# Will this change to a Trainium2 kernel pass its check?

The kernel runs 3 model parts in a row (internvit, dcn, santa) on the 8 cores of one Trainium2 chip. It is written with Tile and Bass and kept as a source tree under src/, which a build step joins into one file. The check builds it, runs it in the instruction-level simulator with the race detector on, and compares the outputs with a reference. The source before the change passes.

## The change

~~~diff
--- a/src/common/exchange.py
+++ b/src/common/exchange.py
@@ -1,8 +1,6 @@
 from contextlib import contextmanager
 from src.common.rank import CORES, GROUP
 from src.common.routes import Route, arms
-def pieces(chunks):
-    return range(chunks // 2), range(chunks // 2, chunks)
 class Exchange:
     def __init__(self, tc):
         self.tc, self.cc, self.left = tc, None, None
@@ -28,10 +26,6 @@
         self.cc.wait_inc(sem, inc, acquire=[out])
     def gather(self, out, mine, pattern="R p f -> S p R f"):
         self._broadcast(out, mine, repeat=pattern)
-    def gather_piece(self, out, mine, piece):
-        at = pieces(mine.shape[1])[piece]
-        chunks = slice(at.start, at.stop)
-        self.gather(out[:, :, chunks, :], mine[:, chunks, :], "R p c t -> S p R c t")
     def scatter(self, out, mine, pattern="R p S f -> S p R f"):
         self._broadcast(out, mine, rearrange=pattern)
     def swap(self, landing, mine, slots=False):
--- a/src/common/rows.py
+++ b/src/common/rows.py
@@ -5,12 +5,12 @@
 def blocks(n):
     return [slice(i, min(i + 32, n)) for i in range(0, n, 32)]
 class Far:
-    def __init__(self, name, rows, width, start=0, gap=0):
-        self.name, self.rows, self.width, self.start, self.gap, self.tensor = name, rows, width, start, gap, None
+    def __init__(self, name, rows, width, start=0):
+        self.name, self.rows, self.width, self.start, self.tensor = name, rows, width, start, None
     def __call__(self, env):
         if self.tensor is None:
-            self.tensor = env.nc.dram_tensor(f"{self.name}_far", [self.rows, self.width + self.gap], BF16)
-        return self.tensor[:, : self.width]
+            self.tensor = env.nc.dram_tensor(f"{self.name}_far", [self.rows, self.width], BF16)
+        return self.tensor[:, :]
     def store(self, env, out):
         env.nc.sync.dma_start(out=out[self.start : self.start + self.rows, :], in_=self(env))
 class FarRows:
--- a/src/dcn/first.py
+++ b/src/dcn/first.py
@@ -1,6 +1,6 @@
 from src.common import evac
-from src.common.exchange import pieces
 from src.common.kinds import ALU, ds
+from src.common.matmul import accumulate
 def fold(env, name):
     for i in (0, 1):
         top = env.sb[f"{name}_{i}"]
@@ -17,19 +17,23 @@
     return ap.rearrange("p (q h) t -> p q (h t)", h=2)
 def bias_plus_one(env):
     env.nc.vector.tensor_scalar(env.sb["dcn_bc0p1"][:], env.vectors.cols("dcn_b_c0"), 1.0, None, ALU.add)
-class Columns:
-    def __init__(self, env, weight, m, ring):
-        self.env, self.weight, self.m, self.ps = env, weight, m, ring.next([128, 8, 64])
-    def multiply(self, piece):
-        for c in pieces(8)[piece]:
-            lhsT = self.env.stream.chunk(self.weight, c)[:, self.m * 128 : (self.m + 1) * 128]
-            self.env.nc.tensor.matmul(self.ps[:], lhsT, self.env.sb["dcn_xT"][:, :, c, :], start=c == 0, stop=c == 7)
-def deep(env, group):
-    for out in for_both(env, "dcn_hid1", group.m):
-        evac.relu(env.nc, "act", out, by_pairs(group.ps[:]), env.vectors.col("dcn_b_d1", group.m))
-def cross(env, group):
-    sb, m = env.sb, group.m
-    for out in for_both(env, "dcn_x1", m):
-        bias, own = sb["dcn_bc0p1"][:, m : m + 1], by_pairs(sb["dcn_own"][:, m])
-        env.nc.vector.scalar_tensor_tensor(out, by_pairs(group.ps[:]), bias, own, ALU.add, ALU.mult)
+def columns(env, weight, m, ring):
+    nc, sb = env.nc, env.sb
+    ps = ring.next([128, 8, 64])
+    first = accumulate(nc, ps[:], [(env.stream.chunk(weight, c)[:, m * 128 : (m + 1) * 128], sb["dcn_xT"][:, :, c, :]) for c in range(8)])
+    if m == 0:
+        env.order.mark(weight, first)
+    return ps
+def deep(env, ring):
+    for m in (0, 1):
+        ps = columns(env, "dcn_wd1", m, ring)
+        for out in for_both(env, "dcn_hid1", m):
+            evac.relu(env.nc, "act", out, by_pairs(ps[:]), env.vectors.col("dcn_b_d1", m))
+def cross(env, ring):
+    nc, sb = env.nc, env.sb
+    for m in (0, 1):
+        ps = columns(env, "dcn_wc0", m, ring)
+        for out in for_both(env, "dcn_x1", m):
+            bias, own = sb["dcn_bc0p1"][:, m : m + 1], by_pairs(sb["dcn_own"][:, m])
+            nc.vector.scalar_tensor_tensor(out, by_pairs(ps[:]), bias, own, ALU.add, ALU.mult)
 
--- a/src/dcn/flow.py
+++ b/src/dcn/flow.py
@@ -6,15 +6,11 @@
 from src.santa.config import MINE
 def columns(env):
     ring, sb = env.banks.ring("dcn"), env.sb
-    groups = {w: [first.Columns(env, w, m, ring) for m in (0, 1)] for w in ("dcn_wd1", "dcn_wc0")}
-    for group in groups["dcn_wd1"] + groups["dcn_wc0"]:
-        group.multiply(0)
     first.own_columns(env)
-    for w, empty, name in (("dcn_wd1", first.deep, "hid1"), ("dcn_wc0", first.cross, "x1")):
-        for group in groups[w]:
-            group.multiply(1)
-            empty(env, group)
-        env.exchange.scatter(sb[f"dcn_{name}r"][:], sb[f"dcn_{name}"][:])
+    first.deep(env, ring)
+    env.exchange.scatter(sb["dcn_hid1r"][:], sb["dcn_hid1"][:])
+    first.cross(env, ring)
+    env.exchange.scatter(sb["dcn_x1r"][:], sb["dcn_x1"][:])
     back.finish_second(env)
     y0 = results.FirstHalfOfY0(env)
     for q in (0, 1):
--- a/src/internvit/back.py
+++ b/src/internvit/back.py
@@ -1,26 +1,23 @@
 from src.common import warm
-from src.common.exchange import pieces
 from src.common.tables import LN_EXP
 from src.internvit import finish, mlp
-from src.internvit.config import CHUNKS
 from src.internvit.front import Project
 def send_part(env, half):
     env.exchange.scatter(env.sb[f"iv_recv{half}"][:], env.sb[f"iv_part{half}"][:].rearrange("p s n t -> p s (n t)"))
 def first_half(env):
     banks = env.banks.ids("iv_mlp")
     second, up = Project(env, 1, env.banks.ring("iv_second")), mlp.Up(env, 0, banks)
-    first, second_piece = pieces(CHUNKS)
-    for m in range(4):
-        up.multiply(m, first)
+    up.multiply(0, range(0, 4))
     second.project(0)
     second.project(1)
-    up.multiply(0, second_piece)
+    up.multiply(0, range(4, 8))
     second.center()
-    up.multiply(1, second_piece)
+    up.multiply(1, range(0, 5))
     second.send()
+    up.multiply(1, range(5, 8))
     for m in range(4):
         if m > 1:
-            up.multiply(m, second_piece)
+            up.multiply(m)
         up.gelu(m)
     mlp.down(env, 0, banks[5:] + banks[:5])
     send_part(env, 0)
@@ -29,8 +26,7 @@
     mlp.up(env, 1, banks[1:])
     env.tables.use(LN_EXP)
     finish.scale(env, 0, finish.total(env, 0, env.banks.ring("iv_small")))
-    for piece in (0, 1):
-        env.exchange.gather_piece(env.sb["dcn_xT"][:], env.sb["iv_yT0"][:], piece)
+    env.exchange.gather(env.sb["dcn_xT"][:], env.sb["iv_yT0"][:], "R p c t -> S p R c t")
     mlp.down(env, 1, banks)
     send_part(env, 1)
     warm.keep(env, banks[2], 5, env.sb["iv_hid1_0"][:])
--- a/src/internvit/front.py
+++ b/src/internvit/front.py
@@ -11,14 +11,9 @@
         self.norm = proj.Norm(self.env, self.half, self.ring)
         self.norm.center()
     def send(self):
+        self.norm.scale()
         sb, half = self.env.sb, self.half
-        full, mine = sb[f"iv_h2all{half}"][:], sb[f"iv_h2{half}"][:]
-        self.norm.scale()
-        if half == 0:
-            for piece in (0, 1):
-                self.env.exchange.gather_piece(full, mine, piece)
-        else:
-            self.env.exchange.gather(full, mine, "R p c t -> S p R c t")
+        self.env.exchange.gather(sb[f"iv_h2all{half}"][:], sb[f"iv_h2{half}"][:], "R p c t -> S p R c t")
         proj.keep(self.env, half, self.ps)
 def vectors(env, ring):
     for page in (0, 1):
--- a/src/results.py
+++ b/src/results.py
@@ -3,7 +3,7 @@
 from src.common.rows import Far, FarRows, PairedRows
 from src.common.tokens import CUTS
 from src.santa.config import PAIR
-FAR = {"y0_1": Far("y0_1", 512, 1024, 512), "y1": Far("y1", 512, 2048, gap=32), "y2": Far("y2", 192, 2048)}
+FAR = {"y0_1": Far("y0_1", 512, 1024, 512), "y1": Far("y1", 512, 2048), "y2": Far("y2", 192, 2048)}
 Y0 = (PairedRows("y0_0", 1024), FarRows(FAR["y0_1"], 1024, CUTS[1]))
 Y1 = FarRows(FAR["y1"], 1024, CUTS[0], rows=128, split=True)
 Y2 = [FarRows(FAR["y2"], 512, [(0, PAIR, 0)], rows=PAIR, split=True, part=i, parts=2, at=64 * i) for i in (0, 1)]
@@ -22,9 +22,8 @@
         for _, rank in arms(self.env.tc, (ENG.SP,)):
             if rank == 0:
                 Y0[0].store(self.env, self.env.outs[0], CUTS[0], slice(slots[0], slots[-1] + 1))
-def send_y1(env):
+def turn_y1(env):
     env.nc.scalar.copy(Y1.mine(env), Y1.turn(env, env.banks.ring("y1"), env.sb["dcn_y1"]))
-    send(env, Y1)
 def send_second_half_of_y0(env):
     env.nc.scalar.copy(Y0[1].mine(env), Y0[1].turn(env, env.banks.ring("y0_1"), env.sb["iv_yT1"]))
     send(env, Y0[1])
--- a/src/santa/flow.py
+++ b/src/santa/flow.py
@@ -6,10 +6,10 @@
 from src.santa.config import MINE, OTHERS
 def tokens(env, y0, dcn, deep):
     halves = [(slice(4 * g, 4 * g + 4), ps) for g, ps in enumerate(deep)]
-    for piece, (chunks, ps) in enumerate(halves):
+    for chunks, ps in halves:
         dcn.join(MINE, chunks, ps)
-        norm.gain(env, chunks)
-        env.exchange.gather_piece(env.sb["sa_hall"][:], env.sb["sa_x"][:], piece)
+    norm.gain(env)
+    env.exchange.gather(env.sb["sa_hall"][:], env.sb["sa_x"][:], "R p c t -> S p R c t")
     env.stream.enter("sa_norm", depth=8, after=["sa_hall"])
     statistics = norm.Statistics(env, env.banks.ring("sa_small"))
     y0.turn()
@@ -29,14 +29,15 @@
         if i == 0:
             spread.combine()
     y0.store(range(4))
+    results.turn_y1(env)
     return spread
 def perceptron(env, spread):
     sb, banks = env.sb, env.banks.ids("sa_up")
+    results.send(env, results.Y1)
     warm.keep(env, env.banks.ids("sa_warm")[0], 16, sb["sa_wup_0"][:, 0, 0:512])
     env.tables.use(GELU)
     first = mlp.FirstUnits(env, banks[:3])
     spread.spread(env.banks.ring("sa_spread"))
-    results.send_y1(env)
     first.finish()
     mlp.up(env, banks[3:] + banks[:3], range(3, 8))
     results.store_far(env, "y1", env.outs[1])
--- a/src/santa/mlp.py
+++ b/src/santa/mlp.py
@@ -1,6 +1,6 @@
 from src.common import evac
-from src.common.exchange import pieces
 from src.common.kinds import ALU
+from src.common.matmul import accumulate
 from src.common.pipeline import Group
 from src.santa.config import HALF, PAIR, SENT
 ALL = slice(None)
@@ -9,7 +9,7 @@
     def __init__(self, env, m):
         sb, self.env, self.nc, self.m = env.sb, env, env.nc, m
         hall, cols = sb["sa_hall"], slice(m * 128, (m + 1) * 128)
-        self.pairs = [[(env.stream.chunk("sa_wup", HALF * h + c)[:, cols], hall[:, h::2, c, :]) for h in (0, 1) for c in piece] for piece in pieces(HALF)]
+        self.pairs = [(env.stream.chunk("sa_wup", HALF * h + c)[:, cols], hall[:, h::2, c, :]) for h in (0, 1) for c in range(HALF)]
         self.out, self.pre, self.coef = sb[f"sa_hid_{m}"][:], sb[f"sa_pre_{m}"][:], sb["sa_coef"][:, m]
     def coefs(self, ps):
         b_up = self.env.vectors.col("santa_b_up", self.m)
@@ -25,18 +25,15 @@
     def __init__(self, env, banks):
         self.units = [Unit(env, m) for m in range(len(banks))]
         self.ps = [env.banks.take(b, Unit.shape) for b in banks]
-        for piece in (0, 1):
-            for unit, ps in zip(self.units, self.ps):
-                last = len(unit.pairs[piece]) - 1
-                for i, (lhsT, rhs) in enumerate(unit.pairs[piece]):
-                    env.nc.tensor.matmul(ps[:], lhsT, rhs, start=piece == i == 0, stop=piece == 1 and i == last)
+        for unit, ps in zip(self.units, self.ps):
+            accumulate(env.nc, ps[:], unit.pairs)
     def finish(self):
         for unit, ps in zip(self.units, self.ps):
             for step in (unit.coefs, unit.center, unit.scale, unit.gelu):
                 step(ps[:])
 def up(env, banks, units):
     sb, units = env.sb, [Unit(env, m) for m in units]
-    groups = [Group(u.shape, [(ALL, u.pairs[0] + u.pairs[1])], "act", u.gelu, u.out, (u.coefs, u.center, u.scale), [u.pre]) for u in units]
+    groups = [Group(u.shape, [(ALL, u.pairs)], "act", u.gelu, u.out, (u.coefs, u.center, u.scale), [u.pre]) for u in units]
     vectors = [env.vectors.page("santa_b_up"), sb["sa_total"][:], sb["sa_inv"][:]]
     weights = [sb[f"sa_wup_{c}"][:] for c in range(2 * HALF)]
     env.pipeline.run("sa_up", groups, banks, weights + [sb["sa_hall"][:]], [sb["sa_coef"][:]], vectors)
--- a/src/santa/norm.py
+++ b/src/santa/norm.py
@@ -8,10 +8,10 @@
 def prepare(env):
     for i, name in enumerate(("g_m", "b_m")):
         env.nc.vector.tensor_copy(env.sb["sa_x"][:, :, PAIR + i], env.vectors.cols(f"santa_{name}"))
-def gain(env, chunks):
-    g = repeat(repeat(env.vectors.cols("santa_g_m")[:, chunks], 2, 2), 3, OWN)
-    out = env.sb["sa_x"][:, chunks, 0:PAIR].rearrange("p m (s t) -> p m s t", s=2)
-    env.nc.vector.tensor_mul(out, tokens(env, chunks), g)
+def gain(env):
+    g = repeat(repeat(env.vectors.cols("santa_g_m"), 2, 2), 3, OWN)
+    out = env.sb["sa_x"][:, :, 0:PAIR].rearrange("p m (s t) -> p m s t", s=2)
+    env.nc.vector.tensor_mul(out, tokens(env), g)
 class Statistics:
     def __init__(self, env, ring):
         self.env, self.nc, self.sb = env, env.nc, env.sb
--- a/src/schedule.py
+++ b/src/schedule.py
@@ -52,16 +52,16 @@
 def layers(env):
     sb, meet = env.sb, env.exchange.open
     units, steps = front.keys_and_values(env)
-    with meet([sb[n][:] for n in ("iv_mixr0", "iv_h2all0", "iv_mixr1")], 4, "first"):
+    with meet([sb[n][:] for n in ("iv_mixr0", "iv_mixr1", "iv_h2all0")], 3, "first"):
         folds = [lambda: dcn_first.fold(env, "dcn_wd1"), lambda: dcn_first.fold(env, "dcn_wc0"), lambda: dcn_first.bias_plus_one(env)]
         front.attention(env, units, steps, folds)
     with meet([sb[n][:] for n in ("iv_h2all1", "iv_recv0")], 2, "second"):
         back.first_half(env)
-    with meet([sb[n][:] for n in ("dcn_xT", "iv_recv1", "dcn_hid1r", "dcn_x1r")], 5, "third"):
+    with meet([sb[n][:] for n in ("dcn_xT", "iv_recv1", "dcn_hid1r", "dcn_x1r")], 4, "third"):
         back.second_half(env)
         y0 = dcn_flow.columns(env)
     env.order.mark("third left", env.exchange.left)
-    with meet([sb[n][:] for n in ("dcn_hid2s", "dcn_statsr", "sa_hall", "sa_statsr")] + [results.FAR["y0_1"](env)], 6, "fourth"):
+    with meet([sb[n][:] for n in ("dcn_hid2s", "dcn_statsr", "sa_hall", "sa_statsr")] + [results.FAR["y0_1"](env)], 5, "fourth"):
         spread = sa_flow.tokens(env, y0, *dcn_flow.tokens(env))
     with meet([sb[n][:] for n in ("sa_recv0", "sa_recv1")] + [results.FAR[n](env) for n in ("y1", "y2")], 5, "fifth"):
         sa_flow.perceptron(env, spread)
~~~

## Review

The diff removes the two-piece gathers and alters the counts given to exchange.open, from 4 to 3, 5 to 4 and 6 to 5, and moves the send of Y1. How does Exchange in src/common/exchange.py count its collectives, which semaphores do they increment, and what happens at open and close?

~~~text
$ cat -n src/common/exchange.py | sed -n '1,60p'
1	from contextlib import contextmanager
2	from src.common.rank import CORES, GROUP
3	from src.common.routes import Route, arms
4	def pieces(chunks):
5	    return range(chunks // 2), range(chunks // 2, chunks)
6	class Exchange:
7	    def __init__(self, tc):
8	        self.tc, self.cc, self.left = tc, None, None
9	    @contextmanager
10	    def open(self, landing, transfers, stream):
11	        with self.tc.collective(replica_groups=GROUP, shared_outs=landing, sems=transfers + 1, stream=stream) as self.cc:
12	            self.used, self.sources, self.counted = 0, [], 0
13	            yield
14	            assert self.used == transfers, (self.used, transfers)
15	            if len(self.sources) > self.counted:
16	                self.leave()
17	    def leave(self):
18	        new, self.counted = self.sources[self.counted :], len(self.sources)
19	        inc = len(new) * self.tc.nc.gpsimd.remote_dma_broadcast_local_sem_inc
20	        self.left = self.cc.wait_inc(self.cc.sems[0], inc, acquire_for_writing=new, block_collective=True)
21	    def next_sem(self):
22	        self.used += 1
23	        return self.cc.sems[self.used]
24	    def _broadcast(self, out, mine, **form):
25	        sem = self.next_sem()
26	        inc = self.cc.remote_dma_broadcast_einops(out, mine, remote_sem=sem, local_sem=self.cc.sems[0], **form)
27	        self.sources.append(mine)
28	        self.cc.wait_inc(sem, inc, acquire=[out])
29	    def gather(self, out, mine, pattern="R p f -> S p R f"):
30	        self._broadcast(out, mine, repeat=pattern)
31	    def gather_piece(self, out, mine, piece):
32	        at = pieces(mine.shape[1])[piece]
33	        chunks = slice(at.start, at.stop)
34	        self.gather(out[:, :, chunks, :], mine[:, chunks, :], "R p c t -> S p R c t")
35	    def scatter(self, out, mine, pattern="R p S f -> S p R f"):
36	        self._broadcast(out, mine, rearrange=pattern)
37	    def swap(self, landing, mine, slots=False):
38	        sem = self.next_sem()
39	        for arm, rank in arms(self.tc):
40	            to, out = Route(arm, rank ^ 1), landing[:, rank % 2, :] if slots else landing
41	            self.cc.remote_dma(out, mine, remote_sem=sem, pid=to.pid, routing_id=to.routing_id, dma_engine_mask=to.engines)
42	            self.cc.wait_inc(sem, Route(arm, rank, rank ^ 1).engines.bit_count(), acquire=[landing])
43	    def send_to_zero(self, pieces, whole):
44	        sem = self.next_sem()
45	        for arm, rank in arms(self.tc):
46	            to = Route(arm, 0)
47	            for out, mine in pieces(rank):
48	                self.cc.remote_dma(out, mine, remote_sem=sem, pid=to.pid, routing_id=to.routing_id, dma_engine_mask=to.engines)
49	            if rank == 0:
50	                arrivals = [Route(arm, 0, sender).engines.bit_count() * len(list(pieces(sender))) for sender in range(CORES)]
51	                self.cc.wait_inc(sem, sum(arrivals), acquire=[whole])
~~~

Line 23 gives each transfer one semaphore, line 14 asserts the count, and line 20 waits for sources at close; sems[0] is shared inside one collective. The diff splits send_y1 into turn_y1 and a later send. In src/results.py, what do send and the Y1 store use?

~~~text
$ cat -n src/results.py | sed -n '1,60p'
1	from src.common.kinds import ENG
2	from src.common.routes import arms
3	from src.common.rows import Far, FarRows, PairedRows
4	from src.common.tokens import CUTS
5	from src.santa.config import PAIR
6	FAR = {"y0_1": Far("y0_1", 512, 1024, 512), "y1": Far("y1", 512, 2048, gap=32), "y2": Far("y2", 192, 2048)}
7	Y0 = (PairedRows("y0_0", 1024), FarRows(FAR["y0_1"], 1024, CUTS[1]))
8	Y1 = FarRows(FAR["y1"], 1024, CUTS[0], rows=128, split=True)
9	Y2 = [FarRows(FAR["y2"], 512, [(0, PAIR, 0)], rows=PAIR, split=True, part=i, parts=2, at=64 * i) for i in (0, 1)]
10	def buffers():
11	    out = [Y0[0].landing("dcn_first", "sa_finish"), Y0[1].own("dcn_deep2", "sa_finish")]
12	    return out + [Y1.own("sa_norm", "sa_finish"), Y2[0].own("sa_norm", "sa_finish")]
13	class FirstHalfOfY0:
14	    def __init__(self, env):
15	        self.env, self.ring, self.turned = env, env.banks.ring("y0_0"), []
16	    def turn(self):
17	        q, xT = len(self.turned), self.env.sb["dcn_xT"]
18	        self.turned.append(Y0[0].turn(self.env, self.ring, [xT[:, 2 * q + d] for d in (0, 1)]))
19	    def copy(self, q):
20	        self.env.nc.scalar.copy(self.env.sb["y0_0"][:, q, :], self.turned[q])
21	    def store(self, slots):
22	        for _, rank in arms(self.env.tc, (ENG.SP,)):
23	            if rank == 0:
24	                Y0[0].store(self.env, self.env.outs[0], CUTS[0], slice(slots[0], slots[-1] + 1))
25	def send_y1(env):
26	    env.nc.scalar.copy(Y1.mine(env), Y1.turn(env, env.banks.ring("y1"), env.sb["dcn_y1"]))
27	    send(env, Y1)
28	def send_second_half_of_y0(env):
29	    env.nc.scalar.copy(Y0[1].mine(env), Y0[1].turn(env, env.banks.ring("y0_1"), env.sb["iv_yT1"]))
30	    send(env, Y0[1])
31	def send(env, rows):
32	    env.exchange.send_to_zero(lambda rank: rows.pieces(env, rank), rows.far(env))
33	def store_far(env, name, out, after=()):
34	    for _, rank in arms(env.tc, (ENG.SP,)):
35	        if rank == 0:
36	            if after:
37	                env.nc.sync.keepalive_nop([env.nc.sync.lower_ap(env.sb[n][:]) for n in after])
38	            FAR[name].store(env, out)
39	def send_y2(env, half):
40	    rows = Y2[half]
41	    env.nc.vector.tensor_copy(rows.mine(env), rows.turn(env, env.banks.ring("y2"), env.sb[f"sa_yT{half}"]))
42	    send(env, rows)
~~~

send_to_zero has one semaphore with core 0 as the target, and Y1.own lives from sa_norm to sa_finish; the meaning of gap remains to be read. The diff also reorders the landing list in src/schedule.py. Which streams, collectives and order marks does that file set around the changed sections?

~~~text
$ cat -n src/schedule.py | sed -n '1,80p'
1	from contextlib import ExitStack
2	from src import results
3	from src.common import consts, vectors
4	from src.common.arena import Arena
5	from src.common.banks import Banks
6	from src.common.env import Env
7	from src.common.kinds import ENG, PSUM
8	from src.common.tables import LN_EXP
9	from src.dcn import config as dcn_config
10	from src.dcn import first as dcn_first
11	from src.dcn import flow as dcn_flow
12	from src.dcn import plan as dcn_plan
13	from src.dcn import weights as dcn_weights
14	from src.internvit import back, front, qkv
15	from src.internvit import config as iv_config
16	from src.internvit import plan as iv_plan
17	from src.internvit import weights as iv_weights
18	from src.santa import config as sa_config
19	from src.santa import flow as sa_flow
20	from src.santa import plan as sa_plan
21	from src.santa import weights as sa_weights
22	STAGES = ["load", "iv_norm", "iv_values", "iv_attend0", "iv_proj0", "iv_proj1", "iv_up0", "iv_down0"]
23	STAGES += ["iv_up1", "iv_finish0", "iv_down1", "dcn_first", "dcn_deep2", "dcn_cross1", "dcn_deep3", "dcn_join"]
24	STAGES += ["sa_norm", "sa_up", "sa_down", "sa_finish"]
25	def run(tc, ins, outs):
26	    with ExitStack() as stack:
27	        pool = stack.enter_context(tc.tile_pool(name="arena", bufs=1))
28	        psum = stack.enter_context(tc.tile_pool(name="banks", bufs=1, space=PSUM))
29	        weights = iv_weights.weights(ins) + dcn_weights.weights(ins) + sa_weights.weights(ins)
30	        bufs = consts.buffers(STAGES[0], STAGES[-1]) + vectors.buffers(STAGES[0], STAGES[-1])
31	        bufs += iv_plan.buffers() + dcn_plan.buffers() + sa_plan.buffers() + results.buffers()
32	        bufs += [b for w in weights for b in w.buffers()]
33	        env = Env(tc, ins, outs, Arena(pool, STAGES, bufs), Banks(psum, iv_plan.BANKS, dcn_plan.BANKS, sa_plan.BANKS))
34	        env.stream.add(iv_weights.first_loads(ins), weights)
35	        stack.enter_context(tc.manual_schedule(engines={ENG.PE, ENG.Activation, ENG.DVE, ENG.Pool, ENG.SP}))
36	        setup(env)
37	        layers(env)
38	def setup(env):
39	    env.tables.use(LN_EXP)
40	    env.rank.on(env.nc.scalar)
41	    env.stream.enter("load", depth=8, upto="dcn_wc1_15")
42	    iv_weights.early_vectors(env)
43	    qkv.prepare(env)
44	    for page, prefix, names in (
45	        (0, "internvit", iv_config.VECTORS),
46	        (0, "dcn", dcn_config.VECTORS),
47	        (1, "dcn", dcn_config.MORE_VECTORS),
48	        (1, "santa", sa_config.VECTORS),
49	    ):
50	        for v in names:
51	            env.vectors.load(page, f"{prefix}_{v}", env.ins[f"{prefix}_{v}"][:], env.nc.gpsimd)
52	def layers(env):
53	    sb, meet = env.sb, env.exchange.open
54	    units, steps = front.keys_and_values(env)
55	    with meet([sb[n][:] for n in ("iv_mixr0", "iv_h2all0", "iv_mixr1")], 4, "first"):
56	        folds = [lambda: dcn_first.fold(env, "dcn_wd1"), lambda: dcn_first.fold(env, "dcn_wc0"), lambda: dcn_first.bias_plus_one(env)]
57	        front.attention(env, units, steps, folds)
58	    with meet([sb[n][:] for n in ("iv_h2all1", "iv_recv0")], 2, "second"):
59	        back.first_half(env)
60	    with meet([sb[n][:] for n in ("dcn_xT", "iv_recv1", "dcn_hid1r", "dcn_x1r")], 5, "third"):
61	        back.second_half(env)
62	        y0 = dcn_flow.columns(env)
63	    env.order.mark("third left", env.exchange.left)
64	    with meet([sb[n][:] for n in ("dcn_hid2s", "dcn_statsr", "sa_hall", "sa_statsr")] + [results.FAR["y0_1"](env)], 6, "fourth"):
65	        spread = sa_flow.tokens(env, y0, *dcn_flow.tokens(env))
66	    with meet([sb[n][:] for n in ("sa_recv0", "sa_recv1")] + [results.FAR[n](env) for n in ("y1", "y2")], 5, "fifth"):
67	        sa_flow.perceptron(env, spread)
~~~

The schedule sets five collectives, lists stages from load to sa_finish, and marks one order, third left, from exchange.left. The diff adds order.mark in src/dcn/first.py and removes the hand-written group. Which lines of src/ mark and consume orders, use exchange.leave or left, and enter streams with after or upto?

~~~text
$ grep -rnE 'order\.|class Order|\.leave\(|exchange\.left|stream\.enter|third left|def accumulate|upto|after=|gap|no_sync|Stream\b' src
src/internvit/front.py:72:        env.stream.enter("iv_attend0", depth=8, after=["iv_mixr0"], upto="dcn_wd3_7")
src/internvit/front.py:74:        env.stream.enter("iv_up0", depth=8, after=["iv_h2all0", "iv_mixr1"], upto="sa_wup_7")
src/schedule.py:41:    env.stream.enter("load", depth=8, upto="dcn_wc1_15")
src/schedule.py:63:    env.order.mark("third left", env.exchange.left)
src/dcn/flow.py:26:    env.stream.enter("dcn_deep2", depth=8, behind="third left", upto="sa_wdown_3")
src/common/arena.py:36:        gaps, end = [], 0
src/common/arena.py:39:                gaps.append((end, o))
src/common/arena.py:41:        if not gaps:
src/common/arena.py:44:        spot = gaps[-1][1] - n if small else gaps[0][0] if b.first is None else min(gaps, key=lambda g: g[1] - g[0])[0]
src/common/stream.py:18:class Stream:
src/common/stream.py:30:    def enter(self, stage, depth=1, behind=None, after=(), upto=None):
src/common/stream.py:32:        n = next((i for i, name in enumerate(names) if name == upto or plan.at[plan.born[name]] > plan.at[stage]), len(names))
src/common/stream.py:40:                self.env.order.hold(section, behind)
src/common/order.py:3:class Order:
src/common/rows.py:8:    def __init__(self, name, rows, width, start=0, gap=0):
src/common/rows.py:9:        self.name, self.rows, self.width, self.start, self.gap, self.tensor = name, rows, width, start, gap, None
src/common/rows.py:12:            self.tensor = env.nc.dram_tensor(f"{self.name}_far", [self.rows, self.width + self.gap], BF16)
src/common/env.py:6:from src.common.stream import Stream
src/common/env.py:17:        self.stream = Stream(self)
src/common/matmul.py:1:def accumulate(nc, out, pairs):
src/common/exchange.py:16:                self.leave()
src/results.py:6:FAR = {"y0_1": Far("y0_1", 512, 1024, 512), "y1": Far("y1", 512, 2048, gap=32), "y2": Far("y2", 192, 2048)}
src/results.py:33:def store_far(env, name, out, after=()):
src/santa/flow.py:13:    env.stream.enter("sa_norm", depth=8, after=["sa_hall"])
src/build.py:187:        order.append(name)
~~~

The grep showed one mark, at src/schedule.py:63, and its one user, the stream at src/dcn/flow.py:26 with behind; Order and accumulate were not printed in full. That file defines columns, which src/schedule.py:62 calls after back.second_half; the gather of dcn_xT stands in second_half, in src/internvit/back.py. What follows columns in the third collective, and what sends and reads stand in order up to the Santa gather?

~~~text
$ cat -n src/dcn/flow.py | sed -n '1,60p'
1	from src import results
2	from src.dcn import first, rest
3	from src.dcn.norm import Norm
4	from src.internvit import back
5	from src.santa import norm as santa
6	from src.santa.config import MINE
7	def columns(env):
8	    ring, sb = env.banks.ring("dcn"), env.sb
9	    groups = {w: [first.Columns(env, w, m, ring) for m in (0, 1)] for w in ("dcn_wd1", "dcn_wc0")}
10	    for group in groups["dcn_wd1"] + groups["dcn_wc0"]:
11	        group.multiply(0)
12	    first.own_columns(env)
13	    for w, empty, name in (("dcn_wd1", first.deep, "hid1"), ("dcn_wc0", first.cross, "x1")):
14	        for group in groups[w]:
15	            group.multiply(1)
16	            empty(env, group)
17	        env.exchange.scatter(sb[f"dcn_{name}r"][:], sb[f"dcn_{name}"][:])
18	    back.finish_second(env)
19	    y0 = results.FirstHalfOfY0(env)
20	    for q in (0, 1):
21	        y0.turn()
22	        y0.copy(q)
23	    return y0
24	def tokens(env):
25	    ring, norm = env.banks.ring("dcn"), Norm(env, env.banks.ring("dcn_small"))
26	    env.stream.enter("dcn_deep2", depth=8, behind="third left", upto="sa_wdown_3")
27	    rest.deep2(env, ring)
28	    results.send_second_half_of_y0(env)
29	    rest.cross1(env, ring, norm)
30	    deep = rest.deep3(env, ring, {0: [norm.statistics, norm.gain]})
31	    results.store_far(env, "y0_1", env.outs[0], ["dcn_statsr"])
32	    santa.prepare(env)
33	    norm.inverse(MINE)
34	    norm.scale(MINE)
35	    return norm, deep
~~~

After the columns come finish_second and the Y0 turns; in tokens, send_second_half_of_y0 precedes the store of y0_1. The diff puts turn_y1 at the end of the Santa tokens and the send at the head of perceptron. In src/santa/flow.py, what stands between, and what else runs in the collectives named fourth and fifth?

~~~text
$ cat -n src/santa/flow.py | sed -n '1,70p'
1	from src import results
2	from src.common import warm
3	from src.common.tables import GELU
4	from src.internvit import back
5	from src.santa import finish, mlp, norm
6	from src.santa.config import MINE, OTHERS
7	def tokens(env, y0, dcn, deep):
8	    halves = [(slice(4 * g, 4 * g + 4), ps) for g, ps in enumerate(deep)]
9	    for piece, (chunks, ps) in enumerate(halves):
10	        dcn.join(MINE, chunks, ps)
11	        norm.gain(env, chunks)
12	        env.exchange.gather_piece(env.sb["sa_hall"][:], env.sb["sa_x"][:], piece)
13	    env.stream.enter("sa_norm", depth=8, after=["sa_hall"])
14	    statistics = norm.Statistics(env, env.banks.ring("sa_small"))
15	    y0.turn()
16	    statistics.mean()
17	    y0.turn()
18	    statistics.variance()
19	    statistics.send()
20	    spread = norm.Spread(env)
21	    for others in OTHERS:
22	        dcn.inverse(others)
23	    y0.copy(2)
24	    y0.copy(3)
25	    for i, others in enumerate(OTHERS):
26	        dcn.scale(others)
27	        for chunks, ps in halves:
28	            dcn.join(others, chunks, ps)
29	        if i == 0:
30	            spread.combine()
31	    y0.store(range(4))
32	    return spread
33	def perceptron(env, spread):
34	    sb, banks = env.sb, env.banks.ids("sa_up")
35	    warm.keep(env, env.banks.ids("sa_warm")[0], 16, sb["sa_wup_0"][:, 0, 0:512])
36	    env.tables.use(GELU)
37	    first = mlp.FirstUnits(env, banks[:3])
38	    spread.spread(env.banks.ring("sa_spread"))
39	    results.send_y1(env)
40	    first.finish()
41	    mlp.up(env, banks[3:] + banks[:3], range(3, 8))
42	    results.store_far(env, "y1", env.outs[1])
43	    for half in (0, 1):
44	        mlp.down(env, half, env.banks.ids("sa_down"))
45	        env.exchange.scatter(sb[f"sa_recv{half}"][:], sb[f"sa_part{half}"][:].rearrange("p s n t -> p s (n t)"))
46	    warm.keep(env, env.banks.ids("sa_warm")[0], 8, sb["sa_wdown_0"][:, 0, 0:512])
47	    ring = env.banks.ring("sa_total")
48	    for half in (0, 1):
49	        finish.total(env, half, ring)
50	        results.send_y2(env, half)
51	        warm.keep(env, env.banks.ids("sa_warm")[0], 5 * (1 - half), sb["sa_wdown_0"][:, 0, 0:512])
52	    results.store_far(env, "y2", env.outs[2])
~~~

Nothing of the opening barrier or of the semaphore allocation has been printed yet; src/common/exchange.py:11 passes sems, stream and shared_outs to tc.collective, and its line 20 passes block_collective to wait_inc. In which library files and lines are collective and wait_inc defined?

~~~text
$ grep -rnE 'def collective|def wait_inc|block_collective|shared_outs|acquire_for_writing|def remote_dma|class .*Collective' lib/concourse
(library or docs, not printed)
~~~

In src/santa/flow.py the Y1 turn moves from after FirstUnits and spread.spread (lines 37 to 39) to after y0.store at line 31; the library grep pointed to lib/concourse/tile.py:603. The hazards are y1's bank, the bytes of Y1.mine, the order on Pool, the gap, the defaults, the marks and the semaphores. Which banks, lifetimes and default arguments do the lines show?

~~~text
$ grep -rnE '"(y1|y0_0|y0_1|sa_small|sa_spread|sa_up|sa_warm|dcn|dcn_small)": |def (multiply|mark|hold|tokens|accumulate|next|take|ring|ids|own|turn|mine)\(|marks|marked|return first|"dcn_(deep3|join|cross1)"|BANKS =|tokens\(env' src
src/internvit/norm_in.py:44:    def turn(self, tiles=range(4)):
src/internvit/mlp.py:11:    def multiply(self, m, chunks=range(CHUNKS)):
src/internvit/plan.py:3:BANKS = {
src/internvit/plan.py:14:    "y0_0": (6, 4, 0, 1),
src/internvit/plan.py:15:    "y0_1": (7,),
src/internvit/plan.py:65:    out += [Buf("iv_yT0", [128, 8, 64], BF16, "iv_finish0", "dcn_deep2"), Buf("iv_yT1", [128, 8, 64], BF16, "dcn_first", "dcn_cross1")]
src/internvit/scores.py:57:    def next(self, shape, dtype=F32):
src/internvit/qkv.py:27:    def multiply(self, tiles=range(4)):
src/schedule.py:23:STAGES += ["iv_up1", "iv_finish0", "iv_down1", "dcn_first", "dcn_deep2", "dcn_cross1", "dcn_deep3", "dcn_join"]
src/schedule.py:65:        spread = sa_flow.tokens(env, y0, *dcn_flow.tokens(env))
src/dcn/first.py:23:    def multiply(self, piece):
src/dcn/flow.py:24:def tokens(env):
src/dcn/plan.py:3:BANKS = {"dcn": (0, 1, 2, 3, 4, 5), "dcn_small": (6, 7), "y1": (3,)}
src/dcn/plan.py:12:        Buf("dcn_x1r", [128, 8, 256], BF16, "iv_up1", "dcn_cross1"),
src/dcn/plan.py:13:        Buf("dcn_pair", [128, 8, 2, 64], BF16, "dcn_first", "dcn_cross1"),
src/dcn/plan.py:14:        Buf("dcn_x1own", [128, 8, 128], BF16, "dcn_cross1", "dcn_cross1"),
src/dcn/plan.py:15:        Buf("dcn_z", [128, 4, 128], F32, "dcn_cross1", "dcn_cross1"),
src/dcn/plan.py:16:        Buf("dcn_x2", [128, 4, 128], BF16, "dcn_cross1", "dcn_cross1"),
src/dcn/plan.py:17:        Buf("dcn_pivot", [128, 128], F32, "dcn_cross1", "sa_norm"),
src/dcn/plan.py:18:        Buf("dcn_x1p", [128, 4, 128], F32, "dcn_cross1", "dcn_cross1"),
src/dcn/plan.py:19:        Buf("dcn_c", [128, 8, 128], BF16, "dcn_cross1", "sa_norm"),
src/dcn/plan.py:20:        Buf("dcn_sq", [128, 8, 128], BF16, "dcn_cross1", "dcn_deep3"),
src/dcn/plan.py:21:        Buf("dcn_ss", [128, 128], F32, "dcn_deep3", "dcn_deep3"),
src/dcn/plan.py:22:        Buf("dcn_stats", [128, 2, 128], F32, "dcn_deep3", "sa_norm"),
src/dcn/plan.py:25:        Buf("dcn_hid2s", [128, 2, 512], BF16, "dcn_deep2", "dcn_deep3"),
src/dcn/plan.py:26:        Buf("dcn_scratch", [128, 2, 128], F32, "dcn_deep3", "sa_norm"),
src/dcn/plan.py:27:        Buf("dcn_total", [128, 128], F32, "dcn_deep3", "sa_norm"),
src/dcn/plan.py:28:        Buf("dcn_inv", [128, 128], F32, "dcn_deep3", "sa_norm"),
src/dcn/plan.py:29:        Buf("dcn_t", [128, 8, 128], F32, "dcn_deep3", "sa_norm"),
src/dcn/plan.py:30:        Buf("dcn_u", [128, 8, 128], F32, "dcn_deep3", "sa_norm"),
src/dcn/plan.py:31:        Buf("dcn_y1", [128, 8, 128], BF16, "dcn_deep3", "sa_finish"),
src/dcn/weights.py:2:FIRST, REST = ("d1", "c0"), (("d2", "dcn_deep2", 2), ("c1", "dcn_cross1", 1), ("d3", "dcn_deep3", 1))
src/dcn/weights.py:5:    return first + [Weight(f"dcn_w{n}", ins[f"dcn_w_{n}"], stage, stage, per) for n, stage, per in REST]
src/common/transpose.py:1:def turn(env, out, in_):
src/common/banks.py:9:    def take(self, bank, shape, dtype=F32):
src/common/banks.py:16:    def ids(self, use):
src/common/banks.py:18:    def ring(self, use):
src/common/banks.py:23:    def next(self, shape, dtype=F32):
src/common/order.py:5:        self.tc, self.marks = tc, {}
src/common/order.py:6:    def mark(self, name, inst):
(57 lines in all)
~~~

The lines show bank 3 for y1, ring banks 0 to 5 for dcn, dcn_y1 living to sa_finish, and a multiply default of range(CHUNKS); santa banks and the gain helper tokens were not shown. The gap belongs to Far in src/common/rows.py. How are y1's pieces, views and store formed, and could the row pitch change them?

~~~text
$ cat -n src/common/rows.py | sed -n '1,75p'
1	from src.common.arena import Buf
2	from src.common.kinds import BF16, P
3	from src.common.rank import CORES
4	from src.common.transpose import turn
5	def blocks(n):
6	    return [slice(i, min(i + 32, n)) for i in range(0, n, 32)]
7	class Far:
8	    def __init__(self, name, rows, width, start=0, gap=0):
9	        self.name, self.rows, self.width, self.start, self.gap, self.tensor = name, rows, width, start, gap, None
10	    def __call__(self, env):
11	        if self.tensor is None:
12	            self.tensor = env.nc.dram_tensor(f"{self.name}_far", [self.rows, self.width + self.gap], BF16)
13	        return self.tensor[:, : self.width]
14	    def store(self, env, out):
15	        env.nc.sync.dma_start(out=out[self.start : self.start + self.rows, :], in_=self(env))
16	class FarRows:
17	    def __init__(self, far, width, cuts, rows=64, split=False, part=0, parts=1, at=0):
18	        self.far, self.width, self.cuts, self.split, self.part, self.parts = far, width, cuts, split, part, parts
19	        self.sides = (0, 1) if split and rows == 128 else (0,)
20	        self.rows, self.at = rows, slice(at, at + rows)
21	    def own(self, first, last):
22	        return Buf(f"{self.far.name}_own", [P, self.width], BF16, first, last)
23	    def mine(self, env):
24	        return env.sb[f"{self.far.name}_own"][self.at, :]
25	    def pieces(self, env, rank):
26	        column = (rank % 2 * self.parts + self.part) * self.width if self.split else 0
27	        for first, n, row in self.cuts:
28	            for s in self.sides:
29	                unit = rank if not self.split else rank // 2 * len(self.sides) + s
30	                to, at = row - self.far.start + unit * n, 64 * s + first
31	                yield self.far(env)[to : to + n, column : column + self.width], self.mine(env)[at : at + n]
32	    def turn(self, env, ring, src):
33	        ps = ring.next([P, self.width // P, P], BF16)
34	        for c in range(self.width // P):
35	            turn(env, ps[self.at, c, :], src[:, c, :])
36	        return ps[self.at].rearrange("p c d -> p (c d)")
37	class PairedRows:
38	    def __init__(self, name, width):
39	        self.name, self.width = name, width
40	    def landing(self, first, last):
41	        return Buf(self.name, [P, CORES // 2, self.width], BF16, first, last)
42	    def turn(self, env, ring, sources):
43	        chunks = self.width // P
44	        ps = ring.next([len(sources) * 64, chunks, P], BF16)
45	        for d, src in enumerate(sources):
46	            for c in range(chunks):
47	                turn(env, ps[64 * d : 64 * d + 64, c, :], src[:, c, :])
48	        return ps[:].rearrange("p c d -> p (c d)")
49	    def store(self, env, out, cuts, slots=slice(None)):
50	        for first, n, row in cuts:
51	            to = out[row : row + CORES * n, :].rearrange("(q d i) f -> d i q f", d=2, i=n)
52	            for i in blocks(n):
53	                for d in (0, 1):
54	                    at = 64 * d + first
55	                    env.nc.sync.dma_start(out=to[d][i, slots], in_=env.sb[self.name][at + i.start : at + i.stop, slots, :])
~~~

Far.store at lines 14 and 15 is one dma_start of 512 rows by 2048 columns; the gap breaks its source rows apart, and the diff makes the source contiguous. Pieces keep their row and column offsets. What do docs/ say of long contiguous transfers and of descriptor limits?

~~~text
$ grep -rnE '65,?53[56]|64 ?Ki?B|contiguous.*(DRAM|descriptor|dma|DMA|row)|[Dd]escriptor.*(limit|most|maximum|max|larg|split|merge|coalesc)|(limit|most|maximum|max|split|merge|coalesc).*[Dd]escriptor' docs
(library or docs, not printed)
~~~

The docs lines pointed to docs/trainium-docs/engines/05-dma-engines.md:156 to 165: a trn2 limit for DMAs on nc.sync or nc.scalar counts each engine's read or write descriptors, and nothing there forbids a 2 MiB contiguous store as such. Still open are the Santa banks beside y1's bank 3, tokens(env), order.mark and accumulate. What do the lines of src/ show of those four?

~~~text
$ grep -rnE 'BANKS = \{|^    "(sa_|iv_)[a-z0-9]+": \(|\binst\b|self\.marks|import.* tokens|def tokens\(|return (first|tokens|insts?)|banks?\.(ring|ids)\(.*(sa_small|sa_spread|sa_warm)|Buf\("(sa_recv|sa_x|sa_hall|sa_gain|iv_mixr|iv_h2all|iv_recv)|def arms|first = |nc\.tensor\.matmul\(out' src
src/internvit/front.py:38:    rows, first = norm_in.Turned(env, 1, turns), qkv.Values(env, 0, mms)
src/internvit/front.py:76:    first = Project(env, 0, units)
src/internvit/plan.py:3:BANKS = {
src/internvit/plan.py:4:    "iv_warm": (0,),
src/internvit/plan.py:5:    "iv_turned": (4, 5, 6, 7),
src/internvit/plan.py:6:    "iv_qkv": (2, 3),
src/internvit/plan.py:8:    "iv_scores": (0, 1, 2, 3),
src/internvit/plan.py:9:    "iv_shifted": (4, 5),
src/internvit/plan.py:10:    "iv_mixed": (6, 7),
src/internvit/plan.py:11:    "iv_mlp": (0, 1, 2, 3, 4, 5),
src/internvit/plan.py:12:    "iv_small": (6, 7),
src/internvit/plan.py:13:    "iv_second": (6, 7, 4),
src/dcn/norm.py:25:            nc.tensor.matmul(out, self.env.consts.mean[FIRST * 128][:], sb["dcn_x2"][:, m, :], start=m == 0, stop=m == FIRST - 1)
src/dcn/flow.py:24:def tokens(env):
src/dcn/plan.py:3:BANKS = {"dcn": (0, 1, 2, 3, 4, 5), "dcn_small": (6, 7), "y1": (3,)}
src/dcn/weights.py:4:    first = [Weight(f"dcn_w{n}", ins[f"dcn_w_{n}"], "dcn_first", "dcn_first", per=4, folded="iv_proj1") for n in FIRST]
src/dcn/weights.py:5:    return first + [Weight(f"dcn_w{n}", ins[f"dcn_w_{n}"], stage, stage, per) for n, stage, per in REST]
src/common/spread.py:7:    env.nc.tensor.matmul(out, env.consts.ones[:], parts, start=True, stop=True)
src/common/order.py:5:        self.tc, self.marks = tc, {}
src/common/order.py:6:    def mark(self, name, inst):
src/common/order.py:7:        self.marks[name] = inst.ins
src/common/order.py:8:    def hold(self, inst, name):
src/common/order.py:9:        self.tc.add_manual_dep(inst, self.marks[name].name, SYNC, reason=f"held behind {name}")
src/common/routes.py:7:        first = arm.logical % TRN2_NUM_CORES_PER_NODE // CORES * CORES
src/common/routes.py:11:def arms(tc, engines=(ENG.Pool,)):
src/common/matmul.py:3:    done = [nc.tensor.matmul(out, lhsT, rhs, start=i == 0, stop=i == last) for i, (lhsT, rhs) in enumerate(pairs)]
src/santa/norm.py:6:def tokens(env, chunks=slice(None)):
src/santa/norm.py:30:            self.nc.tensor.matmul(out, self.weights, self.sb["sa_sq"][:, m, :], start=m == 0, stop=m == HALF - 1)
src/santa/flow.py:7:def tokens(env, y0, dcn, deep):
src/santa/flow.py:14:    statistics = norm.Statistics(env, env.banks.ring("sa_small"))
src/santa/flow.py:35:    warm.keep(env, env.banks.ids("sa_warm")[0], 16, sb["sa_wup_0"][:, 0, 0:512])
src/santa/flow.py:37:    first = mlp.FirstUnits(env, banks[:3])
src/santa/flow.py:38:    spread.spread(env.banks.ring("sa_spread"))
src/santa/flow.py:46:    warm.keep(env, env.banks.ids("sa_warm")[0], 8, sb["sa_wdown_0"][:, 0, 0:512])
src/santa/flow.py:51:        warm.keep(env, env.banks.ids("sa_warm")[0], 5 * (1 - half), sb["sa_wdown_0"][:, 0, 0:512])
src/santa/plan.py:3:BANKS = {"sa_warm": (7,), "sa_up": (6, 1, 2, 4, 5, 0, 3), "sa_spread": (7,), "sa_down": (0, 1, 2, 3, 4, 5), "sa_small": (6, 7), "sa_total": (6, 7), "y2": (4, 5)}
src/santa/plan.py:14:        Buf("sa_x", [128, 8, 50], BF16, "dcn_deep3", "sa_finish"),
src/santa/plan.py:15:        Buf("sa_hall", [128, 8, 8, 50], BF16, "dcn_deep2", "sa_up"),
~~~

Santa's banks sa_small (6, 7), sa_spread (7) and the first three of sa_up (6, 1, 2) avoid y1's bank 3; tokens defaults to slice(None); mark stores inst.ins; accumulate's return was not shown. The library grep pointed to lib/concourse/tile.py:603. How does a collective order its waits, opening and semaphores for the altered counts and an early Y1 send?

~~~text
$ cat -n lib/concourse/tile.py | sed -n '603,682p'
(library or docs, not printed)
~~~

lib/concourse/tile.py:604 to 682 says that collectives take slots of a shared ring, that a ready signal waits among other things for the arrivals announced by then on its slots (settled ones excepted), that on equal replica groups different streams do not share a token, and that sends counted on a local_sem slot need an executed wait ahead of the next REBASE and of a signal by which another core may overwrite a source. Ring size and accumulate's return were not read. Does the check accept the whole change?

## Verdict

1. The change merges three two-piece gathers, undoes the interleaved matmuls of the dcn columns and of FirstUnits, drops y1_far's gap, and moves Y1's turn and send earlier.
2. Counts: the new totals each lose one transfer per merged gather (4 to 3, 5 to 4, 6 to 5), as exchange.py:14 asserts. Exchange.leave (lines 17 to 20) multiplies by the sources appended, so sems[0] follows. Arrival semaphores stay one per transfer (lines 21 to 23).
3. Ring slots shift. The library text in tile.py makes a ready signal wait for the arrivals announced by then on the slots it takes, settled ones excepted, which likely covers this; the ring size was not read.
4. Banks: y1 uses bank 3 (dcn/plan.py:3). sa_small (6, 7), sa_spread (7), sa_warm (7) and FirstUnits' (6, 1, 2) avoid it; the sa_up tuple names bank 3 last.
5. Y1.own lives from sa_norm to sa_finish (results.py:12), so the earlier copy stays inside its lifetime. A tile planned to end at dcn_join but read later was not ruled out.
6. The Y1 send stays inside the fifth collective, whose landings include y1; core 0 still waits for the whole tensor (exchange.py:49 to 51) before store_far.
7. Gap: pieces keep rows and columns (rows.py:25 to 31). The 2 MiB store is cut into descriptors; no limit read forbids it.
8. tokens and multiply have full defaults; order.mark needs an instruction, and accumulate's return stays open, likely the first matmul.
9. The heaviest risk is the early send with shifted slots; it likely passes.

Forecast: passes.

## The check

~~~text
tile_stack_internvit_dcn_santa.py: 52 modules, 1664 lines
Relative error of output 0 in the simulator: 3.244e-03
Relative error of output 1 in the simulator: 5.148e-03
Relative error of output 2 in the simulator: 5.715e-03
1 passed
~~~

## What the pass rests on

The changed kernel passed, which does not by itself show the reason. The count, the acquired tensor and the executed wait of src/common/exchange.py are candidates for what the merged gathers and early Y1 send rest on. On which lines does lib/concourse/tile.py define wait_inc?

~~~text
$ grep -rnE 'def wait_inc|acquire_for_writing|announced|synchronizes' lib/concourse/tile.py
(library or docs, not printed)
~~~

The matches pointed to lib/concourse/tile.py:727 for wait_inc, with its docstring and body through 806. The edit must remove one guard and nothing else. What does the body do with an acquire list that leaves out the landing tile, and which later instructions still wait for the arrivals?

~~~text
$ cat -n lib/concourse/tile.py | sed -n '727,806p'
(library or docs, not printed)
~~~

By the docstring, an access that this core makes later to a buffer which the peers wrote and acquire= names waits for the arrivals, while an executing wait may name none. The patch keeps the semaphore, the count and the marker, and names the source instead of the landing for the gathers. Does the check then find a reader ahead of the arrivals?

Line 28 of src/common/exchange.py (before the change) acquires the landing of each broadcast. After the merge, one such wait covers all chunks of iv_h2all0, dcn_xT or sa_hall, where two waits did before, so the readers of both halves rest on it. With the source named instead, the announced count stays the same but the wait no longer names the landing that later instructions read. The tensor engine's first Up matmuls should likely read iv_h2all0 before the peers have written it.

~~~diff
--- a/src/common/exchange.py
+++ b/src/common/exchange.py
@@ -23,7 +23,7 @@
         sem = self.next_sem()
         inc = self.cc.remote_dma_broadcast_einops(out, mine, remote_sem=sem, local_sem=self.cc.sems[0], **form)
         self.sources.append(mine)
-        self.cc.wait_inc(sem, inc, acquire=[out])
+        self.cc.wait_inc(sem, inc, acquire=[mine if "repeat" in form else out])
     def gather(self, out, mine, pattern="R p f -> S p R f"):
         self._broadcast(out, mine, repeat=pattern)
     def scatter(self, out, mine, pattern="R p S f -> S p R f"):
~~~

The build likely succeeds, and the run on the cores stops at a read of a gathered landing, likely iv_h2all0, as a bad read (conflicting or uninitialized bytes), or else as the race detector's RaceCondition there.

~~~text
tile_stack_internvit_dcn_santa.py: 52 modules, 1664 lines
E   concourse.bass_interp.WorkerRaceCondition: Worker process crashed during simulation: 1 (exit code 1), 2 (exit code 1), 3 (exit code 1), 4 (exit code 1), 5 (exit code 1), 6 (exit code 1), 7 (exit code 1), 8 (exit code 1)
E   Worker 1 raised bass_rust.RaceCondition: Multi-core race on iv_h2all0_700: prior op issued by core 0, current op issued by core 0 (detected on core 0)
E   READ(iv_h2all0_700) without proper synchronization with prior op WRITE(iv_h2all0_700) that updates collective_2_88 to 2, but this READ only waited on collective_2_88 >= 0.
E   Prior Instruction I-1110 :  PL RemoteDMABroadcastHostgenTriggerAnt wait:S[DVE_88]>=106 out=[dt.bfloat16@iv_h2all0_700_set:[[4096, 128], [1, 4096]]] in=[dt.bfloat16@iv_h20_1078_set:[[512, 128], [1, 512]]] contiguous_bytes=1024 remote_sem=115 remote_sem_name=collective_2_88 local_sem_update=SyncUpdate(sync_type='semaphore', id=113, ant_name='collective_0_88', update_mode='sem-add-imm', update_value=16, update_reg=None) src_stride_d=0 src_stride_i=262144 src_stride_j=0 dst_stride_s=1024 dst_stride_i=262144 dst_stride_j=0 dim_i=128 dim_j=1 dst_shared=False cce=0 cce_dtype=0 replica_group_size=8 port_peer_only=False  layer=timed_kernel
E   Current Instruction I-1252 :  PE Matmult wait:S[PE_88]>=447 out=[dt.float32@bank0_98_1248_set:[[512, 128], [1, 512]]] in=[dt.bfloat16@iv_h2all0_700_set:[[4096, 128], [512, 8], [1, 64]], dt.bfloat16@iv_wup_0_144_set:[[1024, 128], [1, 128]]] start_tensor_calc=True stop_tensor_calc=False tile_size=(128, 128) tile_position=(0, 0) ldweights=False  layer=timed_kernel
E   Prior WRITE AP: PhysicalAccessPattern(ap=[[4096, 128], [1, 512]], offset=0, dtype=dt.bfloat16, dynamic_ap_info=None, memref='iv_h2all0_700', memsetref='iv_h2all0_700_set', shape_register=None, bass_ap=None)
E   Current READ AP: PhysicalAccessPattern(ap=[[4096, 128], [512, 8], [1, 64]], offset=0, dtype=dt.bfloat16, dynamic_ap_info=None, memref='iv_h2all0_700', memsetref='iv_h2all0_700_set', shape_register=None, bass_ap=None)
E   Shadow view of prior WRITE:748
E   Shadow view of current READ:827
E   Prior Instruction Traceback:
E     File "test_sim_stack_internvit_dcn_santa.py", line 1161, in test_tile_stack_internvit_dcn_santa
E       _rtest()
E     File "test_sim_stack_internvit_dcn_santa.py", line 867, in test_tile_stack_internvit_dcn_santa
E       _ret = tile_stack_internvit_dcn_santa_kernel(tc, ins, outs)
E     File "src/main.py:17, in tile_stack_internvit_dcn_santa_kernel
E       schedule__run(tc, ins, outs)
E     File "src/schedule.py:37, in schedule__run
E       schedule__layers(env)
E     File "src/schedule.py:57, in schedule__layers
E       internvit_front__attention(env, units, steps, folds)
E     File "src/internvit/front.py:86, in internvit_front__attention
E       step()
E     File "src/internvit/front.py:16, in send
E       self.env.exchange.gather(sb[f"iv_h2all{half}"][:], sb[f"iv_h2{half}"][:], "R p c t -> S p R c t")
E     File "src/common/exchange.py:28, in gather
E       self._broadcast(out, mine, repeat=pattern)
E     File "src/common/exchange.py:24, in _broadcast
E       inc = self.cc.remote_dma_broadcast_einops(out, mine, remote_sem=sem, local_sem=self.cc.sems[0], **form)
E     File "concourse/tile.py", line 989, in remote_dma_broadcast_einops
E     File "concourse/bass.py", line 830, in remote_dma_broadcast_einops
E   Current Instruction Traceback:
E     File "test_sim_stack_internvit_dcn_santa.py", line 1161, in test_tile_stack_internvit_dcn_santa
E       _rtest()
E     File "test_sim_stack_internvit_dcn_santa.py", line 867, in test_tile_stack_internvit_dcn_santa
E       _ret = tile_stack_internvit_dcn_santa_kernel(tc, ins, outs)
E     File "src/main.py:17, in tile_stack_internvit_dcn_santa_kernel
E       schedule__run(tc, ins, outs)
E     File "src/schedule.py:37, in schedule__run
...
E     File "src/internvit/mlp.py:15, in multiply
E       self.env.nc.tensor.matmul(self.ps[m][:], lhsT, h2[:, :, c, :], start=c == 0, stop=c == internvit_config__CHUNKS - 1)
E   caused by RuntimeError: in instruction I-1252: OpDebugInfo(OpDebugInfoData { op_name: None, tensorizer_id: None, filename: Some("tile_stack_internvit_dcn_santa.py"), lineno: Some(1169), bass_funcname: Some("internvit_mlp__Up.multiply"), kernel_name: Some("test_tile_stack_internvit_dcn_santa:timed_kernel"), 
E   (The other workers' errors are in this exception's `raised`, and on stderr.)
1 failed
~~~

## Why

In src/common/exchange.py, `_broadcast` gives each send one arrival semaphore and then calls wait_inc with the landing in acquire=. The merged gather of iv_h2all0 has one such wait, where its two pieces had one each. A patch that named the source instead in every gather, with semaphore and announced count kept, built, and its run failed: worker 1 raised RaceCondition. A PE Matmult from multiply in src/internvit/mlp.py read iv_h2all0; its wait on collective_2_88 was for >= 0, while the broadcast's write updates it to 2. The runs do not isolate dcn_xT, sa_hall, the altered counts, the earlier Y1 turn and send, or the dropped gap.

To carry away: in both passing versions each gather's wait named its landing, and with the source named instead a matmul's read of iv_h2all0 raced with the broadcast's write.

Read before the verdict: src/common/exchange.py:1-60, src/results.py:1-60, src/schedule.py:1-80, src/dcn/flow.py:1-60, src/santa/flow.py:1-70, src/common/rows.py:1-75, lib/concourse/tile.py:603-682.
